# Will this change to a Trainium2 kernel pass its check?

The kernel runs 3 model parts in a row (swinl, vae, smol135) on the 8 cores of one Trainium2 chip. It is written with Tile and Bass and kept as a source tree under src/, which a build step joins into one file. The check builds it, runs it in the instruction-level simulator with the race detector on, and compares the outputs with a reference. The source before the change passes.

## The change

~~~diff
--- a/src/common/arena.py
+++ b/src/common/arena.py
@@ -34,8 +34,8 @@
     return start
 class Arena:
     def __init__(self, steps, bufs):
-        order = {s: i for i, s in enumerate(steps)}
-        span = lambda b: (order[b.first], order[b.last])
+        self.order, self.now = {s: i for i, s in enumerate(steps)}, 0
+        span = self.span
         self.bufs = {b.name: b for b in bufs}
         assert len(self.bufs) == len(bufs), [b.name for b in bufs if self.bufs[b.name] is not b]
         sb = [b for b in bufs if b.space == "sbuf"]
@@ -43,12 +43,18 @@
         self.start |= first_fit([b for b in bufs if b.space == "psum"], span, BANKS)
         self.high = max(self.start[b.name] + b.units for b in sb) * Buf.unit
         self.tiles, self.pools = {}, {}
+    def span(self, b):
+        return self.order[b.first], self.order[b.last]
+    def step(self, name):
+        assert self.order[name] >= self.now, name
+        self.now = self.order[name]
     def open(self, tc, stack):
         self.pools["sbuf"] = stack.enter_context(tc.sbuf_pool(name="arena", bufs=1))
         self.pools["psum"] = stack.enter_context(tc.psum_pool(name="banks", bufs=1))
     def _tile(self, name, space):
         b = self.bufs[name]
-        assert b.space == space, name
+        first, last = self.span(b)
+        assert b.space == space and first <= self.now <= last, f"{name} in step {list(self.order)[self.now]}"
         if name not in self.tiles:
             at = self.start[name] * b.unit
             self.tiles[name] = self.pools[space].tile(b.shape, b.dtype, name=name, offset=at)
--- a/src/common/base.py
+++ b/src/common/base.py
@@ -19,4 +19,6 @@
         return self.arena.sbuf(name)
     def ps(self, name):
         return self.arena.psum(name)
+    def step(self, name):
+        self.arena.step(name)
 
--- a/src/common/vectors.py
+++ b/src/common/vectors.py
@@ -9,12 +9,12 @@
             n += -(-sizes[name] // width)
         self.n = n
         assert n <= PARTS, n
-    def plan(self, first, last):
+    def plan(self, first, turn, last):
         t = self.tag
         return [
-            sb(f"{t}_rows", [self.n, PARTS], first, first),
-            sb(f"{t}_cols", [PARTS, self.n], first, last, F32),
-            ps(f"{t}_turn", [PARTS, self.n], first, first, BF),
+            sb(f"{t}_rows", [self.n, PARTS], first, turn),
+            sb(f"{t}_cols", [PARTS, self.n], turn, last, F32),
+            ps(f"{t}_turn", [PARTS, self.n], turn, turn, BF),
         ]
     def blank(self, k):
         if any(w < PARTS or k.ins[n].shape[-1] % w for n, w in self.spec):
--- a/src/schedule.py
+++ b/src/schedule.py
@@ -24,41 +24,64 @@
 STEPS = (
     *("s_begin", "s_norm", "s_attn", "s_swap", "s_mlp"),
     *("v_gn1", "v_conv1", "v_conv2", "v_gn3", "v_tail"),
-    *("m_in", "m_attn", "m_mlp", "end"),
+    *("m_pre", "m_in", "m_attn", "m_mlp", "v_own"),
 )
 EDGES = np.array([[r > 0, r < v_config.IN - 1] for r in range(CORES)], np.float32)
 def all_buffers():
-    return consts.plan("s_begin", "end") + s_plan.plan() + v_plan.plan() + m_plan.plan()
-def swinl(k, stream):
+    return consts.plan("s_begin", "v_own") + s_plan.plan() + v_plan.plan() + m_plan.plan()
+def swinl(k):
     with k.tc.manual_schedule(engines={ENG.PE, ENG.Activation, ENG.DVE}):
+        k.step("s_norm")
         s_norm.run(k)
         attention.run(k)
     mix.swap(k)
+    k.step("s_swap")
     proj.base(k)
     proj.run(k)
+    k.step("s_mlp")
     s_mlp.run(k)
-def vae(k):
+def vae(k, stream):
+    k.step("v_gn1")
     v_norm.take_over(k, k.sb("s_yT"))
     v_norm.first(k)
+    m_plan.COLS.blank(k)
+    stream.run(m_plan.weight_loads(k))
+    stream.run(m_plan.value_loads(k))
+    k.step("v_conv1")
     conv.first(k)
     v_norm.second(k)
+    k.step("v_conv2")
     conv.second(k)
+    k.step("v_gn3")
     v_norm.third(k)
     v_qkv.keys_values(k)
+    k.step("v_tail")
     v_qkv.tail_queries(k)
     tail.part(k)
+    s_store.turn(k)
+    s_store.send(k)
+    own.spread(k)
     tail.combine(k)
 def smol(k):
+    k.step("m_in")
     m_qkv.run(k)
+    k.step("m_attn")
     cache.pad_scores(k)
     m_attend.scores(k)
     m_attend.values(k)
     m_attend.shares(k)
     m_attend.mix(k)
+    k.step("m_mlp")
     m_mlp.project(k)
     m_mlp.hidden(k)
     m_mlp.down(k)
     m_mlp.finish(k)
+def outputs(k):
+    k.step("v_own")
+    s_store.store(k)
+    v_qkv.own_queries(k)
+    own.run(k)
+    own.store(k)
 def prepare(k, stream):
     s_plan.COLS.blank(k)
     stream.run(s_plan.first_loads(k))
@@ -75,15 +98,14 @@
     consts.build_group_mean(k, v_config.CH // v_config.GROUPS, v_config.ROWS / v_config.N)
     consts.build_edge(k, k.nc.inline_tensor(EDGES, name="edges"))
     tail.key_mask(k)
-def prepare_rest(k, stream):
+def loads_ahead(k, stream):
     stream.run(v_plan.loads(k))
+    for i in range(2):
+        stream.run(m_plan.key_load(k, i))
     v_plan.COLS.turn(k)
     conv.bias(k)
-    for i in range(2):
-        stream.run(m_plan.key_load(k, i))
-    stream.run(m_plan.value_loads(k))
-    m_plan.COLS.blank(k)
-    stream.run(m_plan.weight_loads(k))
+def cache_ahead(k, stream):
+    k.step("m_pre")
     m_plan.COLS.turn(k)
     cache.rotations(k)
     cache.blanks(k)
@@ -99,12 +121,11 @@
         k = Kit(tc, ins, outs, arena)
         stream = Stream(k)
         prepare(k, stream)
-        swinl(k, stream)
-        prepare_rest(k, stream)
-        vae(k)
-        s_store.run(k)
-        smol(k)
-        v_qkv.own_queries(k)
-        own.spread(k)
-        own.run(k)
+        swinl(k)
+        loads_ahead(k, stream)
+        with tc.manual_schedule(engines={ENG.Pool}):
+            vae(k, stream)
+            cache_ahead(k, stream)
+            smol(k)
+            outputs(k)
 
--- a/src/smol/plan.py
+++ b/src/smol/plan.py
@@ -14,22 +14,22 @@
     return cache | {f"smol135_w_{n}": (None, SHARD) for n in ("gate", "up")} | {"smol135_w_down": (SHARD, None)}
 def plan():
     pairs = SEQ * KV
-    out = COLS.plan("v_gn1", "m_mlp")
+    out = COLS.plan("v_gn1", "m_pre", "m_mlp")
     out += [
         sb("m_wqkv", [PARTS, KT, QKV], "v_gn1", "m_in"),
         sb("m_wo", [PARTS, 2, G, CH], "v_gn1", "m_mlp"),
         sb("m_wgu", [PARTS, KT, 2 * HC], "v_gn1", "m_mlp"),
         sb("m_wd", [HP, 2, CH], "v_gn1", "m_mlp"),
-        sb("m_k0", [PARTS, TILES, DH], "s_mlp", "v_conv2"),
-        sb("m_k1", [PARTS, TILES, DH], "s_mlp", "v_conv2"),
-        sb("m_kT", [PARTS, pairs, PAIRS * 128], "s_mlp", "m_attn"),
-        sb("m_knew", [PARTS, pairs], "v_gn1", "m_attn"),
-        sb("m_v", [PARTS, pairs, TILES, DH], "s_mlp", "m_attn"),
-        sb("m_rot", [DH, 2, DH], "v_gn1", "m_in"),
-        sb("m_sel", [TOK, SEQ], "v_gn1", "m_in"),
-        sb("m_stack", [PARTS, 32], "v_gn1", "m_attn"),
-        sb("m_q", [PARTS, pairs, 64], "v_gn1", "m_attn"),
-        sb("m_vnew", [PARTS, pairs * DH], "v_gn1", "m_attn"),
+        sb("m_k0", [PARTS, TILES, DH], "s_mlp", "m_pre"),
+        sb("m_k1", [PARTS, TILES, DH], "s_mlp", "m_pre"),
+        sb("m_kT", [PARTS, pairs, PAIRS * 128], "m_pre", "m_attn"),
+        sb("m_knew", [PARTS, pairs], "m_pre", "m_attn"),
+        sb("m_v", [PARTS, pairs, TILES, DH], "v_gn1", "m_attn"),
+        sb("m_rot", [DH, 2, DH], "m_pre", "m_in"),
+        sb("m_sel", [TOK, SEQ], "m_pre", "m_in"),
+        sb("m_stack", [PARTS, 32], "m_pre", "m_attn"),
+        sb("m_q", [PARTS, pairs, 64], "m_pre", "m_attn"),
+        sb("m_vnew", [PARTS, pairs * DH], "m_pre", "m_attn"),
         sb("m_xg", [PARTS, KT, TOK], "m_in", "m_in"),
         sb("m_sq", [PARTS, 4, TOK], "m_in", "m_in"),
         sb("m_rms", [TOK, 4], "m_in", "m_mlp", F32),
@@ -42,8 +42,8 @@
         sb("m_side", [1, 8, 128], "m_attn", "m_attn", F32),
         sb("m_weight", [PARTS, 32], "m_attn", "m_attn"),
         sb("m_pv", [PARTS, pairs * DH], "m_attn", "m_attn"),
-        sb("m_mix", [PARTS, SEQ, 2, G], "v_gn1", "m_mlp"),
-        sb("m_mixes", [PARTS, 8, 2 * SEQ * G], "v_gn1", "m_mlp"),
+        sb("m_mix", [PARTS, SEQ, 2, G], "m_pre", "m_mlp"),
+        sb("m_mixes", [PARTS, 8, 2 * SEQ * G], "m_pre", "m_mlp"),
         sb("m_mid", [TOK, CH], "m_mlp", "m_mlp", F32),
         sb("m_midb", [TOK, CH], "m_mlp", "m_mlp"),
         sb("m_junk", [TOK, CH], "m_mlp", "m_mlp"),
@@ -51,11 +51,11 @@
         sb("m_gate", [TOK, HC], "m_mlp", "m_mlp", F32),
         sb("m_hid", [TOK, HC], "m_mlp", "m_mlp"),
         sb("m_hidT", [HP, 2, TOK], "m_mlp", "m_mlp"),
-        sb("m_part", [PARTS, KT * TOK], "v_gn1", "m_mlp", F32),
-        sb("m_parts", [PARTS, 8, KT * TOK], "v_gn1", "m_mlp", F32),
+        sb("m_part", [PARTS, KT * TOK], "m_pre", "m_mlp", F32),
+        sb("m_parts", [PARTS, 8, KT * TOK], "m_pre", "m_mlp", F32),
         sb("m_sum", [PARTS, KT, TOK], "m_mlp", "m_mlp", F32),
         sb("m_out", [TOK, CH], "m_mlp", "m_mlp"),
-        *[ps(f"m_kTp{i}", [PARTS, 4, 128], "s_mlp", "v_conv2", BF) for i in range(2)],
+        *[ps(f"m_kTp{i}", [PARTS, 4, 128], "m_pre", "m_pre", BF) for i in range(2)],
         ps("m_xp", [TOK, 512], "m_in", "m_in", BF),
         ps("m_qkvp", [TOK, 2, 512], "m_in", "m_in"),
         ps("m_small", [PARTS, 512], "m_in", "m_in"),
@@ -86,5 +86,5 @@
 def key_load(k, i):
     return [Load(f"m_k{i % 2}", [(k.sb(f"m_k{i % 2}")[:], _cache(k, "k")[:, i])])]
 def value_loads(k):
-    return [Load("m_v", [(k.sb("m_v")[:, i], _cache(k, "v")[:, i])]) for i in range(SEQ * KV)]
+    return [Load("m_v", [(k.sb("m_v")[:, i], _cache(k, "v")[:, i]) for i in range(SEQ * KV)])]
 
--- a/src/swinl/attention.py
+++ b/src/swinl/attention.py
@@ -12,6 +12,8 @@
                 scores.product(k, s, h)
         for kind, i in FILL.get(s, ()):
             (qkv.queries_keys if kind == "qk" else qkv.values)(k, i)
+        if s == SECOND:
+            k.step("s_attn")
         if 0 <= second < UNITS:
             scores.weights(k, second)
         if now:
--- a/src/swinl/config.py
+++ b/src/swinl/config.py
@@ -7,6 +7,7 @@
 QK_ROWS = CG + 2 * PER
 KT = CH // 128
 HT = HID // 128
+PIECE = 6
 ROW_TILES = ((0, 128), (128, 128), (256, 64))
 SPLIT = PER * WIN // 2
 OWN = WIN // 2
--- a/src/swinl/mlp.py
+++ b/src/swinl/mlp.py
@@ -1,6 +1,6 @@
 from src.common.base import FN
 from src.common.norms import shift
-from src.swinl.config import HT, KT, OWN, TILE
+from src.swinl.config import HT, KT, OWN, PIECE, TILE
 from src.swinl.plan import COLS
 STEP, RING = 3, 4
 STEPS = HT // STEP
@@ -10,7 +10,7 @@
         m = s * STEP + n
         out = acc[:, n * OWN : (n + 1) * OWN]
         for t in range(KT):
-            left = k.sb("s_wup")[:, t, m * 128 : (m + 1) * 128]
+            left = k.sb(f"s_wup{m // PIECE}")[:, t, m % PIECE * 128 : (m % PIECE + 1) * 128]
             nc.tensor.matmul(out, lhsT=left, rhs=k.sb("s_h2")[:, t, :], start=t == 0, stop=t == KT - 1)
     for n in range(STEP):
         m = s * STEP + n
@@ -21,7 +21,7 @@
 def _down(k, s):
     for m in range(s * STEP, (s + 1) * STEP):
         for o in range(KT):
-            left = k.sb("s_wdown")[:, m, o * 128 : (o + 1) * 128]
+            left = k.sb(f"s_wdown{m // PIECE}")[:, m % PIECE, o * 128 : (o + 1) * 128]
             fresh = m == 0 and o % 3 == 0
             k.nc.tensor.matmul(_out(k, o), lhsT=left, rhs=k.sb("s_hid")[:, m, :], start=fresh, stop=m == HT - 1, skip_group_check=True)
 def _residual(k):
--- a/src/swinl/norm.py
+++ b/src/swinl/norm.py
@@ -4,12 +4,13 @@
 from src.swinl.plan import COLS
 def run(k):
     nc = k.nc
-    x, xn, mv, eye = k.sb("s_x"), k.sb("s_xn"), k.sb("s_mv"), k.sb("eye")
+    xn, mv, eye = k.sb("s_xn"), k.sb("s_mv"), k.sb("eye")
     turn = k.ps("s_turn0"), k.ps("s_turn1")
     for i, (r0, rn) in enumerate(ROW_TILES):
-        row_stats(k, x[:rn, i, :], k.sb("s_stats")[:rn, i], mv[:rn, i, 0:2], 384)
+        x = k.sb(f"s_x{i}")[:rn]
+        row_stats(k, x, k.sb("s_stats")[:rn, i], mv[:rn, i, 0:2], 384)
         inv_sqrt_log(k, mv[:rn, i, 2:3], mv[:rn, i, 1:2], EPS)
-        centre_scale(nc.vector, xn[:rn, i, :], x[:rn, i, :], mv[:rn, i, 0:1], mv[:rn, i, 2:3])
+        centre_scale(nc.vector, xn[:rn, i, :], x, mv[:rn, i, 0:1], mv[:rn, i, 2:3])
         for c in range(KT):
             nc.tensor.transpose(turn[c // 3][:, c % 3, r0 : r0 + rn], xn[:rn, i, c * 128 : (c + 1) * 128], eye[:rn, :rn])
     for c in range(KT):
--- a/src/swinl/plan.py
+++ b/src/swinl/plan.py
@@ -3,7 +3,7 @@
 from src.common.base import BF, F32, PARTS
 from src.common.stream import Load
 from src.common.vectors import Columns
-from src.swinl.config import CG, CH, CM, GROUPS, HANKEL, HANKEL_FIRST, HID, HT, KT, OWN, PER, QK_ROWS, ROW_TILES, TILE, WIN
+from src.swinl.config import CG, CH, CM, GROUPS, HANKEL, HANKEL_FIRST, HID, HT, KT, OWN, PER, PIECE, QK_ROWS, ROW_TILES, TILE, WIN
 COLS = Columns(
     "s",
     [("swinl_g_a", 128), ("swinl_b_a", 128), ("swinl_g_m", 128), ("swinl_b_m", 128), ("swinl_b_up", 128), ("swinl_b_down", 128)]
@@ -16,21 +16,21 @@
     return heads | {"swinl_x": (("core_a", "core_b"), None), "swinl_pos_bias": ("hbm", None)}
 def plan():
     tiles = len(ROW_TILES)
-    out = COLS.plan("s_begin", "s_mlp")
+    out = COLS.plan("s_begin", "s_begin", "s_mlp")
     out += [
-        sb("s_x", [PARTS, tiles, CH], "s_norm", "s_norm"),
+        *[sb(f"s_x{i}", [PARTS, CH], "s_begin", "s_norm") for i in range(tiles)],
         sb("s_xn", [PARTS, tiles, CH], "s_norm", "s_norm"),
         sb("s_stats", [PARTS, tiles, 2, 6], "s_norm", "s_norm", F32),
         sb("s_mv", [PARTS, tiles, 3], "s_norm", "s_norm", F32),
         sb("s_hT", [PARTS, KT, WIN], "s_norm", "s_norm"),
-        sb("s_wqkv", [PARTS, 3, KT, CM], "s_norm", "s_norm"),
-        sb("s_bqs", [CG, GROUPS], "s_norm", "s_norm", F32),
-        sb("s_bv", [PARTS, CM], "s_norm", "s_norm"),
-        sb("s_pick", [2 * PER, PER], "s_norm", "s_norm"),
+        *[sb(f"s_w{n}", [PARTS, KT, CM], "s_begin", "s_norm") for n in "qkv"],
+        sb("s_bqs", [CG, GROUPS], "s_begin", "s_norm", F32),
+        sb("s_bv", [PARTS, CM], "s_begin", "s_norm"),
+        sb("s_pick", [2 * PER, PER], "s_begin", "s_norm"),
         sb("s_q", [QK_ROWS, GROUPS, WIN], "s_norm", "s_attn"),
-        sb("s_k", [QK_ROWS, GROUPS, PER, WIN], "s_norm", "s_attn"),
+        sb("s_k", [QK_ROWS, GROUPS, PER, WIN], "s_begin", "s_attn"),
         sb("s_v", [PARTS, tiles, CM], "s_norm", "s_attn"),
-        sb("s_hankel", [PARTS, GROUPS * PER, HANKEL], "s_norm", "s_attn"),
+        *[sb(f"s_hankel{g}", [PARTS, PER, HANKEL], "s_begin", "s_attn") for g in range(GROUPS)],
         sb("s_sum", [PARTS, WIN], "s_norm", "s_attn"),
         sb("s_max", [PARTS, 3, PER], "s_norm", "s_attn", F32),
         sb("s_parts", [PARTS, 3, 2 * PER], "s_norm", "s_attn"),
@@ -39,20 +39,20 @@
         sb("s_mine", [CG, GROUPS, OWN], "s_attn", "s_swap"),
         sb("s_theirs0", [CG, GROUPS - 1, OWN], "s_norm", "s_swap"),
         sb("s_theirs1", [CG, 1, OWN], "s_norm", "s_swap"),
-        sb("s_wo", [CG, 2 * GROUPS, CH], "s_norm", "s_swap"),
-        sb("s_own", [TILE, 2, CH], "s_norm", "s_swap"),
-        sb("s_bo", [1, CH], "s_norm", "s_swap"),
+        *[sb(f"s_wo{i}", [CG, GROUPS, CH], "s_begin", "s_swap") for i in range(2)],
+        *[sb(f"s_own{i}", [TILE, CH], "s_begin", "s_swap") for i in range(2)],
+        sb("s_bo", [1, CH], "s_begin", "s_swap"),
         sb("s_midb", [TILE, 2, CH], "s_swap", "s_mlp"),
         sb("s_midn", [TILE, 2, CH], "s_swap", "s_swap"),
         sb("s_stats2", [TILE, 2, 2, 6], "s_swap", "s_swap", F32),
         sb("s_mv2", [TILE, 2, 3], "s_swap", "s_swap", F32),
         sb("s_h2", [PARTS, KT, OWN], "s_swap", "s_mlp"),
-        sb("s_wup", [PARTS, KT, HID], "s_norm", "s_mlp"),
-        sb("s_wdown", [PARTS, HT, CH], "s_norm", "s_mlp"),
+        *[sb(f"s_wup{i}", [PARTS, KT, PIECE * 128], "s_begin", "s_mlp") for i in range(HT // PIECE)],
+        *[sb(f"s_wdown{i}", [PARTS, PIECE, CH], "s_begin", "s_mlp") for i in range(HT // PIECE)],
         sb("s_hid", [PARTS, HT, OWN], "s_mlp", "s_mlp"),
         sb("s_yT", [PARTS, KT, OWN], "s_mlp", "v_tail"),
-        sb("s_y", [TILE, 2, CH], "v_gn1", "v_tail"),
-        sb("s_all", [TILE, 8, 2, CH], "v_gn1", "v_tail"),
+        sb("s_y", [TILE, 2, CH], "v_tail", "v_tail"),
+        sb("s_all", [TILE, 8, 2, CH], "v_tail", "v_own"),
         ps("s_turn0", [PARTS, 3, WIN], "s_norm", "s_norm", BF),
         ps("s_turn1", [PARTS, 3, WIN], "s_norm", "s_norm", BF),
         ps("s_qp", [CG, WIN], "s_norm", "s_norm"),
@@ -62,7 +62,7 @@
         ps("s_den", [PARTS, WIN], "s_norm", "s_attn"),
         ps("s_turn2", [PARTS, KT, OWN], "s_swap", "s_swap", BF),
         ps("s_down", [PARTS, 2, 512], "s_mlp", "s_mlp"),
-        ps("s_yturn", [TILE, KT, PARTS], "v_gn1", "v_tail", BF),
+        ps("s_yturn", [TILE, KT, PARTS], "v_tail", "v_tail", BF),
     ]
     out += [ps(f"s_s{i}", [PARTS, WIN], "s_norm", "s_attn") for i in range(2)]
     out += [ps(f"s_sT{i}", [PARTS, 2, 512], "s_attn", "s_attn") for i in range(2)]
@@ -71,32 +71,32 @@
     out += [ps(f"s_o{i}", [TILE, 2, 512], "s_swap", "s_swap") for i in range(2)]
     return out
 def first_loads(k):
-    ins, x, w = k.ins, k.sb("s_x"), k.sb("s_wqkv")
-    out = [Load("s_x", [(x[:rn, i, :], ins["swinl_x"][r0 : r0 + rn, :])]) for i, (r0, rn) in enumerate(ROW_TILES)]
+    out = [Load(f"s_x{i}", [(k.sb(f"s_x{i}")[:rn], k.ins["swinl_x"][r0 : r0 + rn, :])]) for i, (r0, rn) in enumerate(ROW_TILES)]
     out += COLS.loads(k, "scalar")
-    return out + [Load("s_wqkv", [(w[:, j], ins[f"swinl_w_{n}"].rearrange("(t p) c -> p t c", p=PARTS))]) for j, n in enumerate("qkv")]
+    return out + [Load(f"s_w{n}", [(k.sb(f"s_w{n}")[:], k.ins[f"swinl_w_{n}"].rearrange("(t p) c -> p t c", p=PARTS))]) for n in "qkv"]
 def _row(k, name, width):
     return k.ins[name].rearrange("(a c) -> a c", a=1).to_broadcast([PARTS, width])
 def attention_loads(k):
-    bias, table, out = k.ins["swinl_pos_bias"][:, :], k.sb("s_hankel"), []
+    bias, out = k.ins["swinl_pos_bias"][:, :], []
     for g in range(GROUPS):
         at = bias.offset + HANKEL_FIRST + g * PER * bias.ap[0][0]
         src = bass.AP(bias.tensor, at, [[1, PARTS], [bias.ap[0][0], PER], [1, HANKEL]])
-        out.append(Load("s_hankel", [(table[:, g * PER : (g + 1) * PER], src)]))
-    return out + [Load("s_bv", [(k.sb("s_bv")[:], _row(k, "swinl_b_v", CM))])]
+        out.append(Load(f"s_hankel{g}", [(k.sb(f"s_hankel{g}")[:], src)]))
+    return out[:1] + [Load("s_bv", [(k.sb("s_bv")[:], _row(k, "swinl_b_v", CM))])] + out[1:]
 def own_rows(k):
     half = k.pid % 2
     for i in range(2):
-        k.nc.sync.dma_start(out=k.sb("s_own")[:, i, :], in_=k.ins["swinl_x"][bass.ds(half * OWN + i * TILE, TILE), :])
+        k.nc.sync.dma_start(out=k.sb(f"s_own{i}")[:], in_=k.ins["swinl_x"][bass.ds(half * OWN + i * TILE, TILE), :])
     for i, at in enumerate((half * CM, CM - half * CM)):
         src = k.ins["swinl_w_o"][bass.ds(at, CM), :].rearrange("(g p) c -> p g c", p=CG)
-        k.nc.sync.dma_start(out=k.sb("s_wo")[:, i * GROUPS : (i + 1) * GROUPS], in_=src)
+        k.nc.sync.dma_start(out=k.sb(f"s_wo{i}")[:], in_=src)
 def mlp_loads(k):
-    up, down = k.sb("s_wup"), k.sb("s_wdown")
     out = [Load("s_bo", [(k.sb("s_bo")[:], k.ins["swinl_b_o"].rearrange("(a c) -> a c", a=1))])]
-    out += [Load("s_wup", [(up[:, t], k.ins["swinl_w_up"][t * PARTS : (t + 1) * PARTS, :])]) for t in range(KT)]
-    for t in range(0, HT, 4):
-        src = k.ins["swinl_w_down"][t * PARTS : (t + 4) * PARTS, :].rearrange("(t p) c -> p t c", p=PARTS)
-        out.append(Load("s_wdown", [(down[:, t : t + 4], src)]))
+    width = PIECE * PARTS
+    for i in range(HT // PIECE):
+        here = slice(i * width, (i + 1) * width)
+        up = k.ins["swinl_w_up"][:, here].rearrange("(t p) c -> p t c", p=PARTS)
+        down = k.ins["swinl_w_down"][here, :].rearrange("(t p) c -> p t c", p=PARTS)
+        out += [Load(f"s_wup{i}", [(k.sb(f"s_wup{i}")[:], up)]), Load(f"s_wdown{i}", [(k.sb(f"s_wdown{i}")[:], down)])]
     return out
 
--- a/src/swinl/proj.py
+++ b/src/swinl/proj.py
@@ -12,16 +12,16 @@
 def base(k):
     for i in range(2):
         bias = (k.sb("ones")[0:1, :TILE], k.sb("s_bo"))
-        _add(k, i, [(k.sb("eye")[:TILE, :TILE], k.sb("s_own")[:, i, :]), bias], start=True)
+        _add(k, i, [(k.sb("eye")[:TILE, :TILE], k.sb(f"s_own{i}")), bias], start=True)
 def sums(k):
     early = GROUPS - 1
-    mine, wo, rows = k.sb("s_mine"), k.sb("s_wo"), [slice(i * TILE, (i + 1) * TILE) for i in range(2)]
+    mine, wo, rows = k.sb("s_mine"), (k.sb("s_wo0"), k.sb("s_wo1")), [slice(i * TILE, (i + 1) * TILE) for i in range(2)]
     for i in range(2):
-        _add(k, i, [(mine[:, g, rows[i]], wo[:, g]) for g in range(GROUPS)])
+        _add(k, i, [(mine[:, g, rows[i]], wo[0][:, g]) for g in range(GROUPS)])
     for i in range(2):
-        _add(k, i, [(k.sb("s_theirs0")[:, g, rows[i]], wo[:, GROUPS + g]) for g in range(early)])
+        _add(k, i, [(k.sb("s_theirs0")[:, g, rows[i]], wo[1][:, g]) for g in range(early)])
     for i in range(2):
-        _add(k, i, [(k.sb("s_theirs1")[:, 0, rows[i]], wo[:, GROUPS + early])], stop=True)
+        _add(k, i, [(k.sb("s_theirs1")[:, 0, rows[i]], wo[1][:, early])], stop=True)
 def norm(k):
     nc, mv, turn = k.nc, k.sb("s_mv2"), k.ps("s_turn2")
     for i in range(2):
--- a/src/swinl/qkv.py
+++ b/src/swinl/qkv.py
@@ -10,19 +10,20 @@
 def scaled_bias(k):
     k.nc.vector.tensor_scalar(out=k.sb("s_bqs")[:], in0=COLS.cols(k, "swinl_b_q", GROUPS, CG), scalar1=SCALE, scalar2=None, op0=ALU.mult)
 def queries_keys(k, g):
-    nc, w, hT = k.nc, k.sb("s_wqkv"), k.sb("s_hT")
-    for j, acc in enumerate((k.ps("s_qp"), k.ps("s_kp"))):
+    nc, hT = k.nc, k.sb("s_hT")
+    for n in "qk":
+        acc, w = k.ps(f"s_{n}p"), k.sb(f"s_w{n}")
         for t in range(KT):
-            nc.tensor.matmul(acc[:], lhsT=w[:, j, t, g * CG : (g + 1) * CG], rhs=hT[:, t, :], start=t == 0, stop=t == KT - 1)
+            nc.tensor.matmul(acc[:], lhsT=w[:, t, g * CG : (g + 1) * CG], rhs=hT[:, t, :], start=t == 0, stop=t == KT - 1)
     out = k.sb("s_q")[:CG, g, :][:, ::-1]
     nc.scalar.activation(out=out, in_=k.ps("s_qp")[:], func=FN.Identity, bias=k.sb("s_bqs")[:, g : g + 1], scale=SCALE)
     for h in range(PER):
         d = slice(h * DH, (h + 1) * DH)
         nc.scalar.activation(out=k.sb("s_k")[d, g, h, :], in_=k.ps("s_kp")[d], func=FN.Identity, bias=COLS.col(k, "swinl_b_k", g, CG)[d])
 def values(k, i):
-    nc, w, hT, acc = k.nc, k.sb("s_wqkv"), k.sb("s_hT"), k.ps("s_vp")
+    nc, w, hT, acc = k.nc, k.sb("s_wv"), k.sb("s_hT"), k.ps("s_vp")
     r, n = ROW_TILES[i]
     for t in range(KT):
-        nc.tensor.matmul(acc[:n], lhsT=hT[:, t, r : r + n], rhs=w[:, 2, t, :], start=t == 0, stop=t == KT - 1)
+        nc.tensor.matmul(acc[:n], lhsT=hT[:, t, r : r + n], rhs=w[:, t, :], start=t == 0, stop=t == KT - 1)
     nc.vector.tensor_add(out=k.sb("s_v")[:n, i, :], in0=acc[:n], in1=k.sb("s_bv")[:n])
 
--- a/src/swinl/scores.py
+++ b/src/swinl/scores.py
@@ -9,7 +9,7 @@
     nc.vector.tensor_tensor_reduce(
         out=k.sb("s_sum")[:n],
         in0=s,
-        in1=k.sb("s_hankel")[:n, g * PER + h, t : t + WIN],
+        in1=k.sb(f"s_hankel{g}")[:n, h, t : t + WIN],
         scale=1.0,
         scalar=LOWEST,
         op0=ALU.add,
@@ -41,7 +41,7 @@
             if step == 0:
                 left, right = k.sb("s_k")[:, g, h, r : r + n], k.sb("s_q")[:, g, cols]
             else:
-                left, right = k.sb("eye")[:, :n], k.sb("s_hankel")[:, g * PER + h, r + cols.start : r + cols.stop]
+                left, right = k.sb("eye")[:, :n], k.sb(f"s_hankel{g}")[:, h, r + cols.start : r + cols.stop]
             nc.tensor.matmul(out, lhsT=left, rhs=right, start=step == 0 and bank in fresh, stop=step == 1, skip_group_check=True)
             fresh.discard(bank)
     out = k.sb(f"s_p{u % 3}")[:n].rearrange("p h t -> p (h t)").rearrange("p (b c) -> p b c", b=2)
--- a/src/swinl/store.py
+++ b/src/swinl/store.py
@@ -1,14 +1,15 @@
 from src.common.exchange import stores_at_root, to_root
 from src.swinl.config import KT, TILE
-def run(k):
+def turn(k):
     nc, y = k.nc, k.sb("s_y")
     for i in range(2):
-        turn = k.ps("s_yturn")
+        acc = k.ps("s_yturn")
         for c in range(KT):
-            nc.tensor.transpose(turn[:, c, :], k.sb("s_yT")[:, c, i * TILE : (i + 1) * TILE], k.sb("eye")[:])
-        nc.vector.tensor_copy(out=y[:, i, :], in_=turn[:].rearrange("p c n -> p (c n)"))
-    every = k.sb("s_all")
-    to_root(k, every, y[:])
+            nc.tensor.transpose(acc[:, c, :], k.sb("s_yT")[:, c, i * TILE : (i + 1) * TILE], k.sb("eye")[:])
+        nc.scalar.copy(out=y[:, i, :], in_=acc[:].rearrange("p c n -> p (c n)"))
+def send(k):
+    to_root(k, k.sb("s_all"), k.sb("s_y")[:])
+def store(k):
     rows = lambda r: k.outs[0][r * 2 * TILE : (r + 1) * 2 * TILE, :].rearrange("(i p) c -> p i c", p=TILE)
-    stores_at_root(k, [(rows(r), every[:, r]) for r in range(8)])
+    stores_at_root(k, [(rows(r), k.sb("s_all")[:, r]) for r in range(8)])
 
--- a/src/vae/own.py
+++ b/src/vae/own.py
@@ -50,8 +50,9 @@
         for t in range(KT):
             nc.tensor.transpose(turn[:, t * 128 : (t + 1) * 128], y[:, t, i * TILE : (i + 1) * TILE], k.sb("eye")[:])
         nc.scalar.copy(out=k.sb("v_y")[:, i, :], in_=turn)
+    to_root(k, k.sb("v_all"), k.sb("v_y")[:], range(IN))
+def store(k):
+    at = lambda r, i: r * N + i * TILE
     every = k.sb("v_all")
-    to_root(k, every, k.sb("v_y")[:], range(IN))
-    at = lambda r, i: r * N + i * TILE
     stores_at_root(k, [(k.outs[1][at(r, i) : at(r, i) + n, :], every[:n, r, i, :]) for r, i, n in key_tiles()])
 
--- a/src/vae/plan.py
+++ b/src/vae/plan.py
@@ -10,11 +10,11 @@
         sb("v_bn", [PARTS, KT, 6], "v_gn1", "v_gn3", F32),
         sb("v_mv", [PARTS, KT, 2], "v_gn1", "v_gn3", F32),
         sb("v_send1", [PARTS, 16], "v_gn1", "v_gn1", F32),
-        sb("v_recv1", [PARTS, 10, 16], "s_norm", "v_gn1", F32),
+        sb("v_recv1", [PARTS, 10, 16], "s_begin", "v_gn1", F32),
         sb("v_send2", [PARTS, 8], "v_conv1", "v_conv1", F32),
-        sb("v_recv2", [PARTS, 8, 8], "s_norm", "v_conv1", F32),
+        sb("v_recv2", [PARTS, 8, 8], "s_begin", "v_conv1", F32),
         sb("v_send3", [PARTS, 8 + KT * TAIL], "v_conv2", "v_gn3", F32),
-        sb("v_recv3", [PARTS, 8, 8 + KT * TAIL], "s_norm", "v_tail", F32),
+        sb("v_recv3", [PARTS, 8, 8 + KT * TAIL], "s_begin", "v_tail", F32),
         sb("v_sum", [PARTS, 8], "v_gn1", "v_gn3", F32),
         sb("v_coef", [PARTS, 5, KT], "v_gn1", "v_gn3", F32),
         ps("v_mean", [PARTS, 8], "v_gn1", "v_gn3"),
@@ -23,20 +23,20 @@
     return [
         sb("v_x", [PARTS, KT, N + 2 * HALO], "v_gn1", "v_conv2"),
         sb("v_h1", [PARTS, KT, N + 4], "v_gn1", "v_conv1"),
-        sb("v_bias1", [PARTS, KT], "v_gn1", "v_conv1", F32),
+        sb("v_bias1", [PARTS, KT], "s_mlp", "v_conv1", F32),
         sb("v_y1", [PARTS, KT, N + 2], "v_conv1", "v_conv2", F32),
         sb("v_h2", [PARTS, KT, N + 2], "v_conv1", "v_conv2"),
-        sb("v_x3", [PARTS, KT, N], "v_conv2", "m_mlp", F32),
+        sb("v_x3", [PARTS, KT, N], "v_conv2", "v_own", F32),
     ] + [ps(f"v_c{i}_{o}", [PARTS, 256], f"v_conv{i}", f"v_conv{i}") for i in (1, 2) for o in range(KT)]
 def tail_plan():
     return [
         sb("v_h3t", [PARTS, KT, TAIL], "v_gn3", "v_tail"),
         sb("v_qt", [PARTS, KT, TAIL], "v_tail", "v_tail"),
-        sb("v_keymask", [1, N], "s_norm", "v_tail"),
+        sb("v_keymask", [1, N], "s_begin", "v_tail"),
         sb("v_pt", [TAIL, N], "v_tail", "v_tail"),
         sb("v_ptT", [TILE, 2, TAIL], "v_tail", "v_tail"),
         sb("v_part", [TAIL, CH // 2 + 2], "v_tail", "v_tail", F32),
-        sb("v_parts", [TAIL, 8, CH // 2 + 2], "s_norm", "v_tail", F32),
+        sb("v_parts", [TAIL, 8, CH // 2 + 2], "s_begin", "v_tail", F32),
         sb("v_share", [TAIL, 4, IN], "v_tail", "v_tail", F32),
         sb("v_diag", [TAIL, IN, TAIL], "v_tail", "v_tail"),
         sb("v_mixt", [PARTS, KT, TAIL], "v_tail", "v_tail"),
@@ -48,30 +48,30 @@
     ]
 def own_plan():
     return [
-        sb("v_q", [PARTS, KT, N], "v_tail", "m_mlp"),
-        sb("v_packet", [PARTS, PACKET], "s_norm", "m_mlp"),
-        sb("v_packets", [PARTS, IN, PACKET], "s_norm", "m_mlp"),
-        sb("v_p", [TILE, 2, ROWS], "m_in", "m_mlp"),
-        sb("v_soft", [TILE, 2, 3], "m_in", "m_mlp", F32),
-        sb("v_pT", [TILE, 2, 2 * IN, TILE], "m_in", "m_mlp"),
-        sb("v_mixT", [PARTS, KT, N], "m_in", "m_mlp"),
-        sb("v_yT", [PARTS, KT, N], "m_in", "m_mlp"),
-        sb("v_y", [TILE, 2, CH], "m_in", "m_mlp"),
-        sb("v_all", [TILE, IN, 2, CH], "m_in", "m_mlp"),
-        ps("v_s", [TILE, 2, 512], "m_in", "m_mlp"),
-        ps("v_pTp", [TILE, 1024], "m_in", "m_mlp", BF),
-        ps("v_wide", [PARTS, 512], "m_in", "m_mlp"),
+        sb("v_q", [PARTS, KT, N], "v_own", "v_own"),
+        sb("v_packet", [PARTS, PACKET], "s_begin", "v_own"),
+        sb("v_packets", [PARTS, IN, PACKET], "s_begin", "v_own"),
+        sb("v_p", [TILE, 2, ROWS], "v_own", "v_own"),
+        sb("v_soft", [TILE, 2, 3], "v_own", "v_own", F32),
+        sb("v_pT", [TILE, 2, 2 * IN, TILE], "v_own", "v_own"),
+        sb("v_mixT", [PARTS, KT, N], "v_own", "v_own"),
+        sb("v_yT", [PARTS, KT, N], "v_own", "v_own"),
+        sb("v_y", [TILE, 2, CH], "v_own", "v_own"),
+        sb("v_all", [TILE, IN, 2, CH], "v_own", "v_own"),
+        ps("v_s", [TILE, 2, 512], "v_own", "v_own"),
+        ps("v_pTp", [TILE, 1024], "v_own", "v_own", BF),
+        ps("v_wide", [PARTS, 512], "v_own", "v_own"),
     ]
 def plan():
-    out = COLS.plan("s_swap", "m_mlp")
+    out = COLS.plan("s_mlp", "s_mlp", "v_own")
     out += [sb(f"v_wc{i}", [PARTS, 3, KT, CH], "s_swap", f"v_conv{i}") for i in (1, 2)]
-    out += [sb(f"v_w{n}", [PARTS, KT, CH], "s_swap", "m_mlp" if n in "qo" else "v_gn3") for n in "qkvo"]
-    out += [sb("v_h3", [PARTS, KT, N], "v_gn3", "m_mlp"), ps("v_kp", [PARTS, 2, 512], "v_gn3", "v_gn3"), ps("v_vp", [TILE, 2, CH], "v_gn3", "v_gn3")]
+    out += [sb(f"v_w{n}", [PARTS, KT, CH], "s_swap", "v_own" if n in "qo" else "v_gn3") for n in "qkvo"]
+    out += [sb("v_h3", [PARTS, KT, N], "v_gn3", "v_own"), ps("v_kp", [PARTS, 2, 512], "v_gn3", "v_gn3"), ps("v_vp", [TILE, 2, CH], "v_gn3", "v_gn3")]
     return out + norm_plan() + conv_plan() + tail_plan() + own_plan()
 def loads(k):
     out = COLS.loads(k)
     tall = lambda src: src.rearrange("(t p) c -> p t c", p=PARTS)
     for i in (1, 2):
-        out += [Load(f"v_wc{i}", [(k.sb(f"v_wc{i}")[:, j], tall(k.ins[f"vae_w_c{i}"][j]))]) for j in range(3)]
+        out += [Load(f"v_wc{i}", [(k.sb(f"v_wc{i}")[:, j], tall(k.ins[f"vae_w_c{i}"][j])) for j in range(3)])]
     return out + [Load(f"v_w{n}", [(k.sb(f"v_w{n}")[:], tall(k.ins[f"vae_w_{n}"]))]) for n in "kvqo"]
 
~~~

## Review

The change adds a live-range assert, moves many tile spans and defers smol cache work behind the VAE. How does first_fit place units, can two spans share bytes, and does a tile access in a wrong step assert?

~~~text
$ cat -n src/common/arena.py | sed -n '1,63p'
1	from math import prod
2	from src.common.base import BF, F32, size_of
3	SBUF_BYTES = 204 * 1024
4	BANK_BYTES = 2048
5	BANKS = 8
6	class Buf:
7	    space, unit = "sbuf", 64
8	    def __init__(self, name, shape, dtype, first, last):
9	        self.name, self.shape, self.dtype, self.first, self.last = name, list(shape), dtype, first, last
10	        self.units = -(-prod(self.shape[1:]) * size_of(dtype) // self.unit)
11	class Bank(Buf):
12	    space, unit = "psum", BANK_BYTES
13	    def __init__(self, name, shape, dtype, first, last, at=None):
14	        super().__init__(name, shape, dtype, first, last)
15	        self.at = at
16	def first_fit(bufs, span, limit):
17	    placed = []
18	    hand = [b for b in bufs if getattr(b, "at", None) is not None]
19	    rest = sorted((b for b in bufs if b not in hand), key=lambda b: -b.units * (1 + span(b)[1] - span(b)[0]))
20	    start = {}
21	    for b in hand + rest:
22	        lo, hi = span(b)
23	        busy = sorted((s, s + n) for s, n, l, h in placed if l <= hi and lo <= h)
24	        at = getattr(b, "at", None)
25	        if at is None:
26	            at = 0
27	            for s, e in busy:
28	                if s - at >= b.units:
29	                    break
30	                at = max(at, e)
31	        assert at + b.units <= limit, f"{b.name}: no room ({at + b.units} of {limit} units)"
32	        placed.append((at, b.units, lo, hi))
33	        start[b.name] = at
34	    return start
35	class Arena:
36	    def __init__(self, steps, bufs):
37	        order = {s: i for i, s in enumerate(steps)}
38	        span = lambda b: (order[b.first], order[b.last])
39	        self.bufs = {b.name: b for b in bufs}
40	        assert len(self.bufs) == len(bufs), [b.name for b in bufs if self.bufs[b.name] is not b]
41	        sb = [b for b in bufs if b.space == "sbuf"]
42	        self.start = first_fit(sb, span, SBUF_BYTES // Buf.unit)
43	        self.start |= first_fit([b for b in bufs if b.space == "psum"], span, BANKS)
44	        self.high = max(self.start[b.name] + b.units for b in sb) * Buf.unit
45	        self.tiles, self.pools = {}, {}
46	    def open(self, tc, stack):
47	        self.pools["sbuf"] = stack.enter_context(tc.sbuf_pool(name="arena", bufs=1))
48	        self.pools["psum"] = stack.enter_context(tc.psum_pool(name="banks", bufs=1))
49	    def _tile(self, name, space):
50	        b = self.bufs[name]
51	        assert b.space == space, name
52	        if name not in self.tiles:
53	            at = self.start[name] * b.unit
54	            self.tiles[name] = self.pools[space].tile(b.shape, b.dtype, name=name, offset=at)
55	        return self.tiles[name]
56	    def sbuf(self, name):
57	        return self._tile(name, "sbuf")
58	    def psum(self, name):
59	        return self._tile(name, "psum")
60	def sb(name, shape, first, last, dtype=BF):
61	    return Buf(name, shape, dtype, first, last)
62	def ps(name, shape, first, last, dtype=F32, at=None):
63	    return Bank(name, shape, dtype, first, last, at)
~~~

Who increments and who waits in the exchanges between cores, and how do to_root and stores_at_root order the send against the receive?

~~~text
$ cat -n src/common/exchange.py | sed -n '1,57p'
1	from concourse.libnrt import PhysicalAddress, get_dma_mask_from_physical, logical_to_physical_core_id
2	from src.common.base import CORES, ENG, EVERYONE
3	NODE_CORES = 128
4	def _everyone(k, dst, src, **form):
5	    with k.tc.collective(replica_groups=EVERYONE, shared_outs=[dst], sems=1) as cc:
6	        (landed,) = cc.sems
7	        count = cc.remote_dma_broadcast_einops(dst, src, remote_sem=landed, **form)
8	        cc.wait_inc(landed, count, acquire=[dst])
9	def gather(k, dst, src):
10	    _everyone(k, dst, src, repeat="R p f -> S p R f")
11	def route(arm, rank):
12	    first = arm.logical - arm.logical % CORES
13	    phys = logical_to_physical_core_id(first + rank, arm.node_id_4, trn_type="TRN2")
14	    to = PhysicalAddress.from_phys(phys)
15	    return dict(pid=to.pnc, routing_id=to.rid, dma_engine_mask=get_dma_mask_from_physical(int(arm) % NODE_CORES, phys))
16	def engines(to):
17	    return to["dma_engine_mask"].bit_count()
18	def swap_pairs(k, parts):
19	    outs = [dst for dst, _ in parts]
20	    with k.tc.collective(replica_groups=EVERYONE, shared_outs=outs, sems=len(parts), alternate_barrier_sems=True) as cc:
21	        for arm in k.tc.SwitchCoreId([ENG.Pool]):
22	            to = route(arm, arm.logical % CORES ^ 1)
23	            for landed, (dst, src) in zip(cc.sems, parts):
24	                cc.remote_dma(dst, src, remote_sem=landed, **to)
25	            for landed, (dst, _) in zip(cc.sems, parts):
26	                cc.wait_inc(landed, engines(to), acquire=[dst])
27	def share(k, dst, src, ranks):
28	    with k.tc.collective(replica_groups=EVERYONE, shared_outs=[dst[:]], sems=1, alternate_barrier_sems=True) as cc:
29	        (landed,) = cc.sems
30	        for arm in k.tc.SwitchCoreId([ENG.Pool]):
31	            me = arm.logical % CORES
32	            if me not in ranks:
33	                cc.wait_entry_barrier(synchronizes=[dst[:]])
34	                continue
35	            for r in ranks:
36	                cc.remote_dma(dst[:, me], src, remote_sem=landed, **route(arm, r))
37	            cc.wait_inc(landed, sum(engines(route(arm, r)) for r in ranks), acquire=[dst[:]])
38	def to_root(k, dst, src, ranks=range(CORES)):
39	    with k.tc.collective(replica_groups=EVERYONE, shared_outs=[dst[:]], sems=1, alternate_barrier_sems=True) as cc:
40	        (landed,) = cc.sems
41	        for arm in k.tc.SwitchCoreId([ENG.Pool]):
42	            me = arm.logical % CORES
43	            if me in ranks:
44	                cc.remote_dma(dst[:, me], src, remote_sem=landed, **route(arm, 0))
45	            else:
46	                cc.wait_entry_barrier(synchronizes=[dst[:]])
47	            if me == 0:
48	                cc.wait_inc(landed, sum(map(_to_first(arm), ranks)), acquire=[dst[:]])
49	def stores_at_root(k, stores):
50	    for arm in k.tc.SwitchCoreId([ENG.SP]):
51	        if arm.logical % CORES == 0:
52	            for out, src in stores:
53	                k.nc.sync.dma_start(out=out, in_=src)
54	def _to_first(arm):
55	    first = arm.logical - arm.logical % CORES
56	    phys = [logical_to_physical_core_id(first + r, arm.node_id_4, trn_type="TRN2") for r in range(CORES)]
57	    return lambda r: get_dma_mask_from_physical(phys[r], phys[0]).bit_count()
~~~

In the shown exchange code swap_pairs, share and to_root call remote_dma and wait_inc in a Pool switch over core ids; _everyone, behind gather, uses no switch. The change merges several loads into one Load with many transfers. How does Stream spread the transfers over queues and engines, and what does a Load name decide?

~~~text
$ cat -n src/common/stream.py | sed -n '1,18p'
1	RING = 20
2	class Load:
3	    def __init__(self, name, copies, queue="sync"):
4	        self.name, self.copies, self.queue = name, copies, queue
5	class Stream:
6	    def __init__(self, k):
7	        self.k, self.count = k, 0
8	        self.ring = [k.tc.alloc_semaphore(f"load_{i}") for i in range(RING)]
9	    def run(self, loads):
10	        for load in loads:
11	            self._issue(load)
12	    def _issue(self, load):
13	        k, landed = self.k, self.ring[self.count % RING]
14	        self.count += 1
15	        queue = getattr(k.nc, load.queue)
16	        with k.tc.tile_critical(name=f"load_{load.name}", done={(landed, 16 * len(load.copies)): [k.sb(load.name)]}):
17	            for out, src in load.copies:
18	                queue.dma_start(out=out, in_=src).then_inc(landed, 16)
~~~

The arena packs by first fit over inclusive step spans, the ring holds 20 semaphores, and the change lets spread run in v_tail. Which tiles and banks do spread, run and own's stores touch, and on which engines?

~~~text
$ cat -n src/vae/own.py | sed -n '1,56p'
1	from src.common.base import ALU, AX, FN
2	from src.common.exchange import share, stores_at_root, to_root
3	from src.vae.config import CH, IN, KEYS, KT, LAST, N, TILE, VALUES, key_tiles
4	from src.vae.plan import COLS
5	from src.vae.tail import project
6	BANKS = ((0, 3), (3, 2))
7	def spread(k):
8	    share(k, k.sb("v_packets"), k.sb("v_packet")[:], range(IN))
9	def _weights(k, i):
10	    nc, packets, s, p, soft = k.nc, k.sb("v_packets"), k.ps("v_s"), k.sb("v_p")[:, i], k.sb("v_soft")[:, i]
11	    for j, (r0, n) in enumerate(BANKS):
12	        for r in range(r0, r0 + n):
13	            valid = LAST if r == IN - 1 else N
14	            out = s[:, j, (r - r0) * N : (r - r0) * N + valid]
15	            for t in range(KT):
16	                keys = packets[:, r, KEYS + t * N : KEYS + t * N + valid]
17	                nc.tensor.matmul(out, lhsT=k.sb("v_q")[:, t, i * TILE : (i + 1) * TILE], rhs=keys, start=t == 0, stop=t == KT - 1)
18	    halves = (s[:, 0, : 3 * N], s[:, 1, : N + LAST])
19	    for j, part in enumerate(halves):
20	        nc.vector.tensor_reduce(out=soft[:, j : j + 1], in_=part, axis=AX.X, op=ALU.max, negate=True)
21	    neg, total = soft[:, 0:1], soft[:, 1:3]
22	    nc.vector.tensor_tensor(out=neg, in0=neg, in1=soft[:, 1:2], op=ALU.min)
23	    for j, part in enumerate(halves):
24	        nc.scalar.activation(out=p[:, j * 3 * N : j * 3 * N + part.shape[1]], in_=part, func=FN.Exp, bias=neg, accum_out=total[:, j : j + 1])
25	    nc.vector.tensor_add(out=total[:, 0:1], in0=total[:, 0:1], in1=total[:, 1:2])
26	    nc.vector.reciprocal(out=total[:, 0:1], in_=total[:, 0:1])
27	    nc.vector.tensor_scalar(out=p, in0=p, scalar1=total[:, 0:1], scalar2=None, op0=ALU.mult)
28	    turn, pT = k.ps("v_pTp")[:, : 2 * IN * TILE].rearrange("p (j q) -> p j q", q=TILE), k.sb("v_pT")[:, i]
29	    for j, (r, c, n) in enumerate(key_tiles()):
30	        at = r * N + c * TILE
31	        nc.tensor.transpose(turn[:n, j, :], p[:, at : at + n], k.sb("eye")[:TILE, :TILE])
32	    nc.vector.tensor_copy(out=pT[:, :j, :], in_=turn[:, :j, :])
33	    nc.vector.tensor_copy(out=pT[:n, j, :], in_=turn[:n, j, :])
34	def run(k):
35	    nc, acc, packets, mixT, pT = k.nc, k.ps("v_wide"), k.sb("v_packets"), k.sb("v_mixT"), k.sb("v_pT")
36	    for i in range(2):
37	        _weights(k, i)
38	    for o in range(KT):
39	        for i in range(2):
40	            out = acc[:, i * TILE : (i + 1) * TILE]
41	            tiles = key_tiles()
42	            for j, (r, c, n) in enumerate(tiles):
43	                at = VALUES + c * CH + o * 128
44	                nc.tensor.matmul(out, lhsT=packets[:n, r, at : at + 128], rhs=pT[:n, i, j, :], start=j == 0, stop=j == len(tiles) - 1)
45	        nc.scalar.activation(out=mixT[:, o, :], in_=acc[:, :N], func=FN.Identity, bias=COLS.col(k, "vae_b_v", o))
46	    y = k.sb("v_yT")
47	    project(k, lambda o: acc[:, N * (o % 2) : N * (o % 2 + 1)], mixT, k.sb("v_x3"), y)
48	    for i in range(2):
49	        turn = k.ps("v_pTp")[:, :CH]
50	        for t in range(KT):
51	            nc.tensor.transpose(turn[:, t * 128 : (t + 1) * 128], y[:, t, i * TILE : (i + 1) * TILE], k.sb("eye")[:])
52	        nc.scalar.copy(out=k.sb("v_y")[:, i, :], in_=turn)
53	    every = k.sb("v_all")
54	    to_root(k, every, k.sb("v_y")[:], range(IN))
55	    at = lambda r, i: r * N + i * TILE
56	    stores_at_root(k, [(k.outs[1][at(r, i) : at(r, i) + n, :], every[:n, r, i, :]) for r, i, n in key_tiles()])
~~~

The change puts own_queries in v_own. Which tiles and banks do keys_values, tail_queries and own_queries touch?

~~~text
$ cat -n src/vae/qkv.py | sed -n '1,31p'
1	from src.common.base import ALU, FN
2	from src.vae.config import CH, KEYS, KT, N, SCALE, TILE, VALUES
3	from src.vae.plan import COLS
4	def _channel(k, w, h, o, out):
5	    for t in range(KT):
6	        k.nc.tensor.matmul(out, lhsT=w[:, t, o * 128 : (o + 1) * 128], rhs=h[:, t, :], start=t == 0, stop=t == KT - 1)
7	def keys_values(k):
8	    nc, h, packet = k.nc, k.sb("v_h3"), k.sb("v_packet")
9	    kp, vp = k.ps("v_kp"), k.ps("v_vp")
10	    at = lambda o: kp[:, o // 2, (o % 2) * N : (o % 2 + 1) * N]
11	    for o in range(KT):
12	        _channel(k, k.sb("v_wk"), h, o, at(o))
13	    for o in range(KT):
14	        out = packet[:, KEYS + o * N : KEYS + (o + 1) * N]
15	        nc.scalar.activation(out=out, in_=at(o), func=FN.Identity, bias=COLS.col(k, "vae_b_k", o))
16	    for i in range(2):
17	        for t in range(KT):
18	            nc.tensor.matmul(vp[:, i, :], lhsT=h[:, t, i * TILE : (i + 1) * TILE], rhs=k.sb("v_wv")[:, t, :], start=t == 0, stop=t == KT - 1)
19	        nc.vector.tensor_copy(out=packet[:TILE, VALUES + i * CH : VALUES + (i + 1) * CH], in_=vp[:, i, :])
20	def _queries(k, h, at, out):
21	    for o in range(KT):
22	        _channel(k, k.sb("v_wq"), h, o, at(o))
23	        bias = COLS.col(k, "vae_b_q", o)
24	        k.nc.vector.tensor_scalar(out=out[:, o, :], in0=at(o), scalar1=bias, scalar2=SCALE, op0=ALU.add, op1=ALU.mult)
25	def tail_queries(k):
26	    _queries(k, k.sb("v_h3t"), lambda o: k.ps("v_qtp")[:, 0, o, :], k.sb("v_qt"))
27	def own_queries(k):
28	    _queries(k, k.sb("v_h3"), lambda o: k.ps("v_wide")[:, (o % 2) * N : (o % 2 + 1) * N], k.sb("v_q"))
29	def blank(k):
30	    k.nc.gpsimd.memset(k.sb("v_packet")[:, VALUES:], 0.0)
31	    k.nc.gpsimd.memset(k.sb("v_packets")[:], 0.0)
~~~

The changed kernel puts Pool under a manual schedule and the stream relies on tile_critical. What do the pages in docs/ say about done semaphores, their reuse by a later section, and manual schedules?

~~~text
$ grep -rnE 'done=|manual_schedule|offset=' docs
(library or docs, not printed)
~~~

The grep pointed to 02-tile.md lines 118 to 194, on critical sections with done= and on manual schedules, where each listed engine issues the region's instructions in written order. The span of s_q still starts in s_norm while prepare runs in step s_begin. Which tiles do prepare and the other functions of src/swinl/qkv.py touch?

~~~text
$ cat -n src/swinl/qkv.py | sed -n '1,27p'
1	from src.common.base import ALU, FN
2	from src.swinl.config import CG, DH, GROUPS, KT, PER, ROW_TILES, SCALE, WIN
3	from src.swinl.plan import COLS
4	def prepare(k):
5	    nc, pick, eye, keys = k.nc, k.sb("s_pick"), k.sb("eye"), k.sb("s_k")
6	    nc.gpsimd.memset(keys[:], 0.0)
7	    nc.vector.tensor_add(out=pick[:], in0=eye[: 2 * PER, :PER], in1=eye[: 2 * PER, PER : 2 * PER])
8	    for h in range(PER):
9	        nc.gpsimd.tensor_copy(out=keys[CG:, :, h, :], in_=pick[:, h : h + 1].unsqueeze(2).to_broadcast([2 * PER, GROUPS, WIN]))
10	def scaled_bias(k):
11	    k.nc.vector.tensor_scalar(out=k.sb("s_bqs")[:], in0=COLS.cols(k, "swinl_b_q", GROUPS, CG), scalar1=SCALE, scalar2=None, op0=ALU.mult)
12	def queries_keys(k, g):
13	    nc, w, hT = k.nc, k.sb("s_wqkv"), k.sb("s_hT")
14	    for j, acc in enumerate((k.ps("s_qp"), k.ps("s_kp"))):
15	        for t in range(KT):
16	            nc.tensor.matmul(acc[:], lhsT=w[:, j, t, g * CG : (g + 1) * CG], rhs=hT[:, t, :], start=t == 0, stop=t == KT - 1)
17	    out = k.sb("s_q")[:CG, g, :][:, ::-1]
18	    nc.scalar.activation(out=out, in_=k.ps("s_qp")[:], func=FN.Identity, bias=k.sb("s_bqs")[:, g : g + 1], scale=SCALE)
19	    for h in range(PER):
20	        d = slice(h * DH, (h + 1) * DH)
21	        nc.scalar.activation(out=k.sb("s_k")[d, g, h, :], in_=k.ps("s_kp")[d], func=FN.Identity, bias=COLS.col(k, "swinl_b_k", g, CG)[d])
22	def values(k, i):
23	    nc, w, hT, acc = k.nc, k.sb("s_wqkv"), k.sb("s_hT"), k.ps("s_vp")
24	    r, n = ROW_TILES[i]
25	    for t in range(KT):
26	        nc.tensor.matmul(acc[:n], lhsT=hT[:, t, r : r + n], rhs=w[:, 2, t, :], start=t == 0, stop=t == KT - 1)
27	    nc.vector.tensor_add(out=k.sb("s_v")[:n, i, :], in0=acc[:n], in1=k.sb("s_bv")[:n])
~~~

The change sets the step to s_attn inside the loop of attention, at stage SECOND, while several norm tiles end in s_norm. In which iterations do the fills and the scores touch them?

~~~text
$ cat -n src/swinl/attention.py | sed -n '1,25p'
1	from src.swinl import mix, qkv, scores
2	from src.swinl.config import GROUPS, PER
3	UNITS = GROUPS * scores.UNITS
4	SECOND, SUMS = 4, 5
5	FILL = {0: [("qk", 1)], 1: [("v", 0), ("v", 1)], 2: [("qk", 2), ("v", 2)], 3: [("qk", 3)]}
6	def run(k):
7	    qkv.queries_keys(k, 0)
8	    for s in range(UNITS + SUMS):
9	        now, second, sums = s < UNITS, s - SECOND, s - SUMS
10	        if now:
11	            for h in range(PER - 1):
12	                scores.product(k, s, h)
13	        for kind, i in FILL.get(s, ()):
14	            (qkv.queries_keys if kind == "qk" else qkv.values)(k, i)
15	        if 0 <= second < UNITS:
16	            scores.weights(k, second)
17	        if now:
18	            scores.product(k, s, PER - 1)
19	            scores.split(k, s)
20	        if 0 < s <= UNITS:
21	            scores.rows(k, s - 1)
22	        if sums >= 0:
23	            mix.accumulate(k, sums)
24	            if sums % scores.UNITS == scores.UNITS - 1:
25	                mix.finish(k, sums // scores.UNITS)
~~~

The grep of docs/ also pointed to 02-tile.md line 184 for the manual region. Which limits does that page put on a manual region and on switches inside it?

~~~text
$ cat -n docs/trainium-docs/programming-models/02-tile.md | sed -n '182,206p'
(library or docs, not printed)
~~~

The manual page (line 206) names one written order that stops the compile: an instruction is in need of a pool slot, and just a later instruction of that engine frees it. The other open hazard is the new assert: do the uses in swinl mlp and proj, smol mlp and qkv, and vae conv name only tiles whose spans hold their step?

~~~text
$ grep -rnE 'k\.(sb|ps)\(f?"(s_(midb|midn|stats2|mv2|h2|hid|yT|turn2|down|o\{|u|g)|m_(xg|sq|rms|x|xp|qkvp|small|mid|midb|midT|junk|gate|hid|hidT|part|parts|sum|out|o|turn2|mid2|own|rot|sel)"|v_(bias|c|y1|h1|h2|wc))' src
src/swinl/proj.py:11:            k.nc.tensor.matmul(k.ps(f"s_o{i}")[:, j, :HALF], lhsT=left, rhs=right[:, cols], start=first, stop=last)
src/swinl/proj.py:26:    nc, mv, turn = k.nc, k.sb("s_mv2"), k.ps("s_turn2")
src/swinl/proj.py:28:        acc = k.ps(f"s_o{i}")
src/swinl/proj.py:30:            nc.vector.bn_stats(out=k.sb("s_stats2")[:, i, j, :], in_=acc[:, j, :HALF])
src/swinl/proj.py:31:        nc.vector.bn_aggr(out=mv[:, i, 0:2], in_=k.sb("s_stats2")[:, i])
src/swinl/proj.py:33:        midn = k.sb("s_midn")[:, i]
src/swinl/proj.py:38:        out, gain, bias = k.sb("s_h2")[:, c, :], COLS.col(k, "swinl_g_m", c), COLS.col(k, "swinl_b_m", c)
src/swinl/proj.py:44:        nc.scalar.copy(out=k.sb("s_midb")[:, i].rearrange("p (j c) -> p j c", j=2), in_=k.ps(f"s_o{i}")[:, :, :HALF])
src/swinl/mlp.py:8:    nc, acc = k.nc, k.ps(f"s_up{s % RING}")
src/swinl/mlp.py:14:            nc.tensor.matmul(out, lhsT=left, rhs=k.sb("s_h2")[:, t, :], start=t == 0, stop=t == KT - 1)
src/swinl/mlp.py:18:        nc.scalar.activation(out=k.sb("s_hid")[:, m, :], in_=src, func=FN.Gelu_apprx_tanh, bias=bias)
src/swinl/mlp.py:20:    return k.ps("s_down")[:, o // 3, (o % 3) * OWN : (o % 3 + 1) * OWN]
src/swinl/mlp.py:26:            k.nc.tensor.matmul(_out(k, o), lhsT=left, rhs=k.sb("s_hid")[:, m, :], start=fresh, stop=m == HT - 1, skip_group_check=True)
src/swinl/mlp.py:30:            left = k.sb("s_midb")[:, i, o * 128 : (o + 1) * 128]
src/swinl/mlp.py:42:        bias, out = COLS.col(k, "swinl_b_down", o), k.sb("s_yT")[:, o, :]
src/swinl/store.py:8:            nc.tensor.transpose(turn[:, c, :], k.sb("s_yT")[:, c, i * TILE : (i + 1) * TILE], k.sb("eye")[:])
src/vae/norm.py:17:    a, b, var, rstd, m = (k.sb("v_coef")[:, i, :] for i in range(5))
src/vae/norm.py:30:    cf = k.sb("v_coef")
src/vae/norm.py:60:    silu(k, k.sb("v_h1"), x)
src/vae/norm.py:61:    pad(k, k.sb("v_h1"), HALO)
src/vae/norm.py:63:    send, recv, y = k.sb("v_send2"), k.sb("v_recv2"), k.sb("v_y1")
src/vae/norm.py:69:    silu(k, k.sb("v_h2"), y)
src/vae/norm.py:70:    pad(k, k.sb("v_h2"), 1)
src/vae/norm.py:72:    nc, send, recv, cf, x = k.nc, k.sb("v_send3"), k.sb("v_recv3"), k.sb("v_coef"), k.sb("v_x3")
src/vae/plan.py:75:        out += [Load(f"v_wc{i}", [(k.sb(f"v_wc{i}")[:, j], tall(k.ins[f"vae_w_c{i}"][j]))]) for j in range(3)]
src/vae/conv.py:5:    w = k.sb(f"v_wc{i}")
src/vae/conv.py:6:    acc = [k.ps(f"v_c{i}_{o}")[:, :n] for o in range(KT)]
src/vae/conv.py:14:    k.nc.gpsimd.tensor_add(out=k.sb("v_bias1")[:], in0=COLS.cols(k, "vae_b_c1c", KT), in1=COLS.cols(k, "vae_time", KT))
src/vae/conv.py:16:    for o, acc in enumerate(_taps(k, 1, k.sb("v_h1"), N + 2)):
src/vae/conv.py:17:        k.nc.scalar.activation(out=k.sb("v_y1")[:, o, :], in_=acc, func=FN.Identity, bias=k.sb("v_bias1")[:, o : o + 1])
src/vae/conv.py:19:    for o, acc in enumerate(_taps(k, 2, k.sb("v_h2"), N)):
src/schedule.py:41:    v_norm.take_over(k, k.sb("s_yT"))
src/smol/mlp.py:8:    nc, acc, wo, mid = k.nc, k.ps("m_o"), k.sb("m_wo"), k.sb("m_mid")
src/smol/mlp.py:15:    nc.vector.tensor_add(out=view(mid), in0=acc[:, :, :HALF], in1=view(k.sb("m_x")))
src/smol/mlp.py:16:    nc.scalar.copy(out=k.sb("m_midb")[:], in_=mid[:])
src/smol/mlp.py:17:    rms = k.sb("m_rms")
src/smol/mlp.py:18:    nc.scalar.activation(out=k.sb("m_junk")[:], in_=mid[:], func=FN.Square, accum_out=rms[:, 2:3])
src/smol/mlp.py:22:    nc, turn, midT, acc, scale = k.nc, k.ps("m_turn2"), k.sb("m_midT"), k.ps("m_mid2")[:TOK, : 2 * HC].rearrange("p (i c) -> p i c", i=2), k.sb("m_rms")[:, 3:4]
src/smol/mlp.py:24:        nc.tensor.transpose(turn[:n, t, :], k.sb("m_midb")[:, t * 128 : t * 128 + n], k.sb("eye")[:TOK, :TOK])
src/smol/mlp.py:30:    nc.scalar.activation(out=k.sb("m_gate")[:], in_=acc[:, 0, :], func=FN.Silu, scale=scale)
(54 lines in all)
~~~

The 21 printed lines of swinl's mlp and proj and of vae's conv look to fit the spans, with 14 of the 54 not shown. The fit in 204 KB is open: which sizes do the config constants give for the tiles of s_begin to s_mlp?

~~~text
$ grep -rnE '^[A-Z][A-Z_, ]* = ' src
src/swinl/proj.py:5:HALF = 384
src/swinl/config.py:1:ROWS, CH, HEADS, DH, WIN, HID = 1280, 768, 24, 32, 320, 3072
src/swinl/config.py:2:EPS, SCALE = 1e-5, 0.176776695
src/swinl/config.py:3:PER = 3
src/swinl/config.py:4:GROUPS = HEADS // 2 // PER
src/swinl/config.py:5:CG = PER * DH
src/swinl/config.py:6:CM = GROUPS * CG
src/swinl/config.py:7:QK_ROWS = CG + 2 * PER
src/swinl/config.py:8:KT = CH // 128
src/swinl/config.py:9:HT = HID // 128
src/swinl/config.py:10:ROW_TILES = ((0, 128), (128, 128), (256, 64))
src/swinl/config.py:11:SPLIT = PER * WIN // 2
src/swinl/config.py:12:OWN = WIN // 2
src/swinl/config.py:13:TILE = OWN // 2
src/swinl/config.py:14:HANKEL = 576
src/swinl/config.py:15:HANKEL_FIRST = 1279 - 319
src/swinl/config.py:16:LOWEST = -3.0e38
src/swinl/mlp.py:5:STEP, RING = 3, 4
src/swinl/mlp.py:6:STEPS = HT // STEP
src/swinl/plan.py:7:COLS = Columns(
src/swinl/attention.py:3:UNITS = GROUPS * scores.UNITS
src/swinl/attention.py:4:SECOND, SUMS = 4, 5
src/swinl/attention.py:5:FILL = {0: [("qk", 1)], 1: [("v", 0), ("v", 1)], 2: [("qk", 2), ("v", 2)], 3: [("qk", 3)]}
src/swinl/scores.py:3:UNITS = len(ROW_TILES)
src/vae/config.py:1:ROWS, CH, GROUPS = 768, 512, 32
src/vae/config.py:2:EPS, SCALE = 1e-6, 0.044194174
src/vae/config.py:3:N = 160
src/vae/config.py:4:TILE = 80
src/vae/config.py:5:IN = 5
src/vae/config.py:6:LAST = ROWS - (IN - 1) * N
src/vae/config.py:7:KT = CH // 128
src/vae/config.py:8:TAIL = 16
src/vae/config.py:9:HALO = 2
src/vae/config.py:10:LOWEST = -3.0e38
src/vae/config.py:11:KEYS, VALUES = 0, KT * N
src/vae/config.py:12:PACKET = VALUES + 2 * CH
src/vae/tail.py:6:SUMS = CH // 2
src/vae/plan.py:6:VECTORS = ("g_r1", "b_r1", "b_c1c", "time", "g_r2", "b_r2", "b_c2c", "g_at", "b_at", "b_q", "b_k", "b_v", "b_o")
src/vae/plan.py:7:COLS = Columns("v", [(f"vae_{n}", 128) for n in VECTORS], {f"vae_{n}": CH for n in VECTORS})
src/vae/own.py:6:BANKS = ((0, 3), (3, 2))
(79 lines in all)
~~~

The last lines gave the swinl and vae sizes but not the smol ones, so the fit of s_mlp and later steps stays partly open.

## Verdict

1. The change moves spans, splits and merges loads, defers the key turns to m_pre, moves send and spread ahead of combine, fixes Pool's order and asserts the step of each tile.
2. Step assert: prepare's tiles now start in s_begin. attention.py calls its last fill at stage 3, before s_attn is set at SECOND = 4. v_bias1, the v vectors and the v weights that loads_ahead uses start by s_mlp. The listing of the mlp and proj uses was cut at 40 of 54 lines, and src/common/consts.py was not read, so this is likely safe, not closed.
3. Shared bytes: arena.py keeps inclusive spans apart, and 02-tile.md line 48 makes a first write wait for earlier users of the bytes.
4. Ring reuse: done values count from a section's entry (02-tile.md line 147), so merged loads may share a semaphore.
5. Collectives: the alternating ones stay swap, to_root, share, to_root.
6. Pool order: spread needs v_packet from v_gn3, and send needs s_y from turn; both are written earlier, so no cycle is seen.
7. Memory weighs most: 204 KB and 8 banks. first_fit was not replayed and smol sizes were not printed, so it stays open; later starts for m_kT and m_v likely ease it.
8. The outcome is likely a pass.

Forecast: passes.

## The check

~~~text
tile_stack_swinl_vae_smol135.py: 32 modules, 1447 lines
Relative error of output 0 in the simulator: 4.280e-03
Relative error of output 1 in the simulator: 4.726e-03
Relative error of output 2 in the simulator: 5.642e-03
1 passed
~~~

## What the pass rests on

The changed kernel passed with relative errors of 4.280e-03, 4.726e-03 and 5.642e-03. The longer life of s_all, from v_tail to v_own, is a candidate. What does 02-tile.md, at line 48 from the earlier grep, say of reading a tile whose bytes a later tile has written?

~~~text
$ cat -n docs/trainium-docs/programming-models/02-tile.md | sed -n '44,68p'
(library or docs, not printed)
~~~

Which exact lines does the changed src/common/arena.py now hold for the step assert, which runs at each lookup of a tile by its name?

~~~text
$ cat -n src/common/arena.py | sed -n '35,69p'
35	class Arena:
36	    def __init__(self, steps, bufs):
37	        self.order, self.now = {s: i for i, s in enumerate(steps)}, 0
38	        span = self.span
39	        self.bufs = {b.name: b for b in bufs}
40	        assert len(self.bufs) == len(bufs), [b.name for b in bufs if self.bufs[b.name] is not b]
41	        sb = [b for b in bufs if b.space == "sbuf"]
42	        self.start = first_fit(sb, span, SBUF_BYTES // Buf.unit)
43	        self.start |= first_fit([b for b in bufs if b.space == "psum"], span, BANKS)
44	        self.high = max(self.start[b.name] + b.units for b in sb) * Buf.unit
45	        self.tiles, self.pools = {}, {}
46	    def span(self, b):
47	        return self.order[b.first], self.order[b.last]
48	    def step(self, name):
49	        assert self.order[name] >= self.now, name
50	        self.now = self.order[name]
51	    def open(self, tc, stack):
52	        self.pools["sbuf"] = stack.enter_context(tc.sbuf_pool(name="arena", bufs=1))
53	        self.pools["psum"] = stack.enter_context(tc.psum_pool(name="banks", bufs=1))
54	    def _tile(self, name, space):
55	        b = self.bufs[name]
56	        first, last = self.span(b)
57	        assert b.space == space and first <= self.now <= last, f"{name} in step {list(self.order)[self.now]}"
58	        if name not in self.tiles:
59	            at = self.start[name] * b.unit
60	            self.tiles[name] = self.pools[space].tile(b.shape, b.dtype, name=name, offset=at)
61	        return self.tiles[name]
62	    def sbuf(self, name):
63	        return self._tile(name, "sbuf")
64	    def psum(self, name):
65	        return self._tile(name, "psum")
66	def sb(name, shape, first, last, dtype=BF):
67	    return Buf(name, shape, dtype, first, last)
68	def ps(name, shape, first, last, dtype=F32, at=None):
69	    return Bank(name, shape, dtype, first, last, at)
~~~

The page says Tile makes a later tile's first write wait for earlier users of its bytes, and arena.py line 57 asserts the step. Does the shortened span of s_all stop the kernel at the build, in step v_own?

The change sends s_y into s_all in v_tail, but stores s_all to the output only in v_own, with the whole of smol in between. The span v_tail to v_own keeps first_fit from giving those bytes to the tiles of m_pre, m_in, m_attn, m_mlp and v_own. With the span ended in v_tail, the planned life no longer covers the store, and the assert at line 57 of src/common/arena.py should refuse the access before any core runs.

~~~diff
--- a/src/swinl/plan.py
+++ b/src/swinl/plan.py
@@ -52,7 +52,7 @@
         sb("s_hid", [PARTS, HT, OWN], "s_mlp", "s_mlp"),
         sb("s_yT", [PARTS, KT, OWN], "s_mlp", "v_tail"),
         sb("s_y", [TILE, 2, CH], "v_tail", "v_tail"),
-        sb("s_all", [TILE, 8, 2, CH], "v_tail", "v_own"),
+        sb("s_all", [TILE, 8, 2, CH], "v_tail", "v_tail"),
         ps("s_turn0", [PARTS, 3, WIN], "s_norm", "s_norm", BF),
         ps("s_turn1", [PARTS, 3, WIN], "s_norm", "s_norm", BF),
         ps("s_qp", [CG, WIN], "s_norm", "s_norm"),
~~~

Likely refused at the build: an AssertionError from src/common/arena.py line 57 with the text "s_all in step v_own", raised from store in src/swinl/store.py, before the simulator starts.

~~~text
tile_stack_swinl_vae_smol135.py: 32 modules, 1447 lines
src/main.py:7: in tile_stack_swinl_vae_smol135_kernel
src/schedule.py:130: in schedule__run
src/schedule.py:81: in schedule__outputs
src/swinl/store.py:14: in swinl_store__store
src/common/base.py:19: in sb
src/common/arena.py:63: in sbuf
src/common/arena.py:57: in _tile
E   AssertionError: s_all in step v_own
1 failed
~~~

## Why

The changed kernel passed, with relative errors of 4.280e-03, 4.726e-03 and 5.642e-03. In src/swinl/plan.py the span of s_all runs from v_tail to v_own, so the lookup of s_all by store in step v_own lies inside it. The try that ended this span in v_tail stopped with "AssertionError: s_all in step v_own", raised at src/common/arena.py line 57 from src/swinl/store.py line 14. That bears out the assert; since no core ran, it does not show whether another tile would have overwritten s_all. The runs also do not isolate Pool's written order, the moved collectives or the merged loads.

In both passing versions the span of s_all reached its store, to v_tail with the store before smol and to v_own with it after smol; the try whose span ended before the store failed.

Read before the verdict: src/common/arena.py:1-63, src/common/exchange.py:1-57, src/common/stream.py:1-18, src/vae/own.py:1-56, src/vae/qkv.py:1-31, src/swinl/qkv.py:1-27, src/swinl/attention.py:1-25, docs/trainium-docs/programming-models/02-tile.md:182-206.
